# Will this change to a Trainium2 kernel pass its check?

The kernel runs 3 model parts in a row (granite350, mixerl, yuan) on the 8 cores of one Trainium2 chip. It is written with Tile and Bass and kept as a source tree under src/, which a build step joins into one file. The check builds it, runs it in the instruction-level simulator with the race detector on, and compares the outputs with a reference. The source before the change passes.

## The change

~~~diff
--- a/src/order.py
+++ b/src/order.py
@@ -1,36 +1,36 @@
 ORDER = [
-    ("consts",), ("squares", 0), ("scales", 0), ("prepare",), ("turn", 0, 0), ("squares", 1), ("turn", 1, 1), ("project", 0), ("rotate", 0),
-    ("scales", 1), ("squares", 2), ("split", 0), ("squares", 3), ("project", 1), ("rotate", 1), ("turn", 2, 0), ("split", 1), ("others",),
-    ("scales", 2), ("peak", 0, 0), ("row", 0), ("turn", 3, 1), ("peak", 1, 0), ("project", 2), ("rotate", 2), ("row", 1), ("scales", 3),
-    ("score", 0, 0), ("value", 0, 0), ("norm", 0), ("split", 2), ("squares", 4), ("project", 3), ("rotate", 3), ("scales", 4), ("mix", 0),
-    ("peak", 2, 0), ("turn", 4, 0), ("score", 1, 0), ("value", 1, 0), ("send", 0), ("squares", 5), ("norm", 1), ("peak", 2, 1), ("mix", 1),
-    ("split", 3), ("send", 1), ("scales", 5), ("row", 2), ("project", 4), ("rotate", 4), ("score", 2, 0), ("score", 2, 1), ("value", 2, 0),
-    ("value", 2, 1), ("turn", 5, 1), ("norm", 2), ("peak", 3, 0), ("mix", 2), ("split", 4), ("resid", 0), ("peak", 3, 1), ("project", 5),
-    ("rotate", 5), ("row", 3), ("clear", 0), ("send", 2), ("rturn", 0), ("resid", 1), ("turn", 6, 0), ("peak", 4, 0), ("score", 3, 0),
-    ("score", 3, 1), ("value", 3, 0), ("value", 3, 1), ("squares", 6), ("peak", 4, 1), ("split", 5), ("rturn", 1), ("peak", 4, 2), ("resid", 2),
-    ("peak", 4, 3), ("squares", 7), ("scales", 6), ("norm", 3), ("project", 6), ("rotate", 6), ("rturn", 2), ("row", 4), ("mix", 3), ("gscale", 0),
-    ("gate", 0), ("hid", 0), ("peak", 5, 0), ("score", 4, 0), ("score", 4, 1), ("value", 4, 0), ("score", 4, 2), ("value", 4, 1), ("value", 4, 2),
-    ("send", 3), ("hturn", 0), ("scales", 7), ("peak", 5, 1), ("norm", 4), ("turn", 7, 1), ("down", 0), ("dsend", 0), ("peak", 5, 2), ("split", 6),
-    ("mix", 4), ("gscale", 1), ("gate", 1), ("hid", 1), ("peak", 5, 3), ("project", 7), ("rotate", 7), ("hturn", 1), ("row", 5), ("gscale", 2),
-    ("gate", 2), ("hid", 2), ("peak", 6, 0), ("split", 7), ("down", 1), ("dsend", 1), ("peak", 6, 1), ("send", 4), ("hturn", 2), ("peak", 6, 2),
-    ("clear", 1), ("diag", 0), ("fold", 0, 0, 0), ("fold", 0, 1, 0), ("down", 2), ("dsend", 2), ("peak", 6, 3), ("score", 5, 0), ("score", 5, 1),
-    ("value", 5, 0), ("score", 5, 2), ("value", 5, 1), ("value", 5, 2), ("norm", 5), ("clear", 2), ("clear", 3), ("add", 0), ("mstat", 0),
-    ("fold", 1, 0, 0), ("fold", 1, 1, 0), ("row", 6), ("resid", 3), ("peak", 7, 0), ("rturn", 3), ("add", 1), ("mstat", 1), ("peak", 7, 1),
-    ("resid", 4), ("mix", 5), ("peak", 7, 2), ("add", 2), ("mstat", 2), ("peak", 7, 3), ("fold", 2, 0, 0), ("fold", 2, 1, 0), ("rturn", 4),
-    ("row", 7), ("mvec",), ("gscale", 3), ("gate", 3), ("hid", 3), ("send", 5), ("score", 6, 0), ("score", 6, 1), ("value", 6, 0), ("score", 6, 2),
-    ("value", 6, 1), ("score", 6, 3), ("value", 6, 2), ("value", 6, 3), ("mcenter", 0), ("mscale", 0), ("mcenter", 1), ("mscale", 1), ("mcenter", 2),
-    ("mscale", 2), ("norm", 6), ("fold", 3, 0, 0), ("fold", 3, 1, 0), ("hturn", 3), ("mup", 0), ("mup", 1), ("mup", 2), ("down", 3), ("dsend", 3),
-    ("mix", 6), ("mdn",), ("mout",), ("resid", 5), ("gscale", 4), ("gate", 4), ("hid", 4), ("send", 6), ("fold", 4, 0, 0), ("fold", 4, 1, 0),
-    ("rturn", 5), ("score", 7, 0), ("score", 7, 1), ("value", 7, 0), ("score", 7, 2), ("value", 7, 1), ("score", 7, 3), ("value", 7, 2),
-    ("value", 7, 3), ("hturn", 4), ("fold", 5, 0, 0), ("fold", 5, 1, 0), ("norm", 7), ("down", 4), ("dsend", 4), ("add", 3), ("mix", 7), ("mprep", 0), ("mprep", 1), ("mprep", 2), ("mprep", 3),
-    ("gscale", 5), ("gate", 5), ("hid", 5), ("resid", 6), ("fold", 6, 0, 0), ("fold", 6, 1, 0), ("rturn", 6), ("hturn", 5), ("fold", 7, 0, 0),
-    ("fold", 7, 1, 0), ("send", 7), ("add", 4), ("mdev",), ("mcup", 0), ("mcup", 1), ("mrow",), ("mcor", 0), ("mcup", 2), ("mcor", 1), ("mcup", 3),
-    ("mcor", 2), ("mcor", 3), ("mcdn", 0), ("mcdn", 1), ("resid", 7), ("mcdn", 2), ("mbias",), ("madd", 0), ("rturn", 7), ("gscale", 6), ("gate", 6),
-    ("hid", 6), ("madd", 1), ("mhand", 0), ("mhand", 1), ("home", 0), ("down", 5), ("dsend", 5), ("hturn", 6), ("madd", 2), ("down", 6), ("dsend", 6),
-    ("gscale", 7), ("gate", 7), ("hid", 7), ("hturn", 7), ("down", 7), ("dsend", 7), ("home", 1), ("yscale",), ("ygate", 0), ("yrow",), ("yact", 0),
-    ("ygate", 1), ("yact", 1), ("yhid", 0), ("ygate", 2), ("yact", 2), ("yhid", 1), ("ygate", 3), ("yact", 3), ("yhid", 2), ("ygate", 4), ("yact", 4),
-    ("yhid", 3), ("ygate", 5), ("yact", 5), ("yhid", 4), ("yhid", 5), ("ydn", 0, 0), ("add", 5), ("ydn", 0, 1), ("add", 6), ("ydn", 1, 0), ("add", 7),
-    ("home", 2), ("yadd", 0, 0), ("ydn", 1, 1), ("show", 0), ("show", 1), ("show", 2), ("yadd", 0, 1), ("yadd", 1, 0), ("show", 3), ("yadd", 1, 1),
-    ("show", 4),
+    ("consts",), ("turn", 0, 0), ("squares", 0), ("scales", 0), ("clear", 0), ("clear", 1), ("clear", 2), ("prepare",), ("turn", 1, 1), ("clear", 3),
+    ("project", 0), ("squares", 1), ("turn", 2, 0), ("scales", 1), ("squares", 2), ("project", 1), ("rotate", 0), ("squares", 3), ("scales", 2),
+    ("project", 2), ("rotate", 1), ("split", 0), ("scales", 3), ("split", 1), ("rotate", 2), ("peak", 0, 0), ("split", 2), ("row", 0), ("peak", 1, 0),
+    ("turn", 3, 1), ("score", 0, 0), ("row", 1), ("peak", 2, 0), ("peak", 2, 1), ("others",), ("value", 0, 0), ("score", 1, 0), ("norm", 0),
+    ("diag", 0), ("row", 2), ("mix", 0), ("value", 1, 0), ("score", 2, 0), ("norm", 1), ("send", 0), ("score", 2, 1), ("mix", 1), ("value", 2, 0),
+    ("value", 2, 1), ("project", 3), ("norm", 2), ("send", 1), ("squares", 4), ("mix", 2), ("rotate", 3), ("turn", 4, 0), ("split", 3), ("scales", 4),
+    ("turn", 5, 1), ("send", 2), ("resid", 0), ("project", 4), ("rturn", 0), ("resid", 1), ("mvec",), ("rotate", 4), ("rturn", 1), ("squares", 5),
+    ("turn", 6, 0), ("resid", 2), ("scales", 5), ("peak", 3, 0), ("project", 5), ("rturn", 2), ("rotate", 5), ("gate", 0), ("squares", 6),
+    ("scales", 6), ("gscale", 0), ("split", 4), ("gscale", 1), ("gate", 1), ("hid", 0), ("split", 5), ("gscale", 2), ("hturn", 0), ("gate", 2),
+    ("hid", 1), ("squares", 7), ("down", 0), ("hid", 2), ("scales", 7), ("hturn", 1), ("project", 6), ("dsend", 0), ("down", 1), ("rotate", 6),
+    ("hturn", 2), ("down", 2), ("dsend", 1), ("split", 6), ("turn", 7, 1), ("dsend", 2), ("peak", 3, 1), ("add", 0), ("project", 7), ("row", 3),
+    ("rotate", 7), ("peak", 4, 0), ("add", 1), ("split", 7), ("mstat", 0), ("mstat", 1), ("score", 3, 0), ("peak", 4, 1), ("mprep", 0), ("mprep", 1),
+    ("add", 2), ("mstat", 2), ("fold", 0, 0, 0), ("value", 3, 0), ("score", 3, 1), ("mprep", 2), ("home", 0), ("mcenter", 0), ("value", 3, 1),
+    ("mcenter", 1), ("mscale", 0), ("mprep", 3), ("mscale", 1), ("norm", 3), ("fold", 0, 1, 0), ("mup", 0), ("diag", 1), ("mup", 1), ("mcenter", 2),
+    ("mix", 3), ("peak", 4, 2), ("mscale", 2), ("peak", 4, 3), ("send", 3), ("fold", 1, 0, 1), ("mup", 2), ("row", 4), ("peak", 5, 0), ("peak", 5, 1),
+    ("mdn",), ("score", 4, 0), ("score", 4, 1), ("score", 4, 2), ("value", 4, 0), ("resid", 3), ("value", 4, 1), ("value", 4, 2), ("norm", 4),
+    ("mout",), ("peak", 5, 2), ("peak", 5, 3), ("rturn", 3), ("mix", 4), ("fold", 1, 1, 1), ("send", 4), ("diag", 2), ("row", 5), ("peak", 6, 0),
+    ("peak", 6, 1), ("score", 5, 0), ("score", 5, 1), ("score", 5, 2), ("peak", 6, 2), ("value", 5, 0), ("peak", 6, 3), ("value", 5, 1),
+    ("fold", 2, 0, 1), ("value", 5, 2), ("row", 6), ("gscale", 3), ("norm", 5), ("peak", 7, 0), ("gate", 3), ("fold", 2, 1, 0), ("diag", 3),
+    ("mdev",), ("mix", 5), ("score", 6, 0), ("mcup", 0), ("hid", 3), ("send", 5), ("fold", 3, 0, 0), ("mcup", 1), ("mrow",), ("mbias",), ("mcup", 2),
+    ("fold", 3, 1, 0), ("diag", 4), ("mcor", 0), ("mcor", 1), ("mcup", 3), ("hturn", 3), ("value", 6, 0), ("mcor", 2), ("peak", 7, 1), ("mcor", 3),
+    ("down", 3), ("mcdn", 0), ("dsend", 3), ("mcdn", 1), ("mcdn", 2), ("resid", 4), ("resid", 5), ("score", 6, 1), ("madd", 0), ("add", 3),
+    ("mhand", 0), ("rturn", 4), ("rturn", 5), ("value", 6, 1), ("score", 6, 2), ("madd", 1), ("score", 6, 3), ("peak", 7, 2), ("mhand", 1),
+    ("value", 6, 2), ("value", 6, 3), ("norm", 6), ("peak", 7, 3), ("fold", 4, 0, 1), ("mix", 6), ("madd", 2), ("send", 6), ("row", 7), ("gscale", 4),
+    ("gscale", 5), ("fold", 4, 1, 1), ("gate", 4), ("hid", 4), ("diag", 5), ("fold", 5, 0, 0), ("gate", 5), ("fold", 5, 1, 0), ("diag", 6),
+    ("hturn", 4), ("hid", 5), ("score", 7, 0), ("score", 7, 1), ("down", 4), ("dsend", 4), ("resid", 6), ("hturn", 5), ("value", 7, 0),
+    ("value", 7, 1), ("score", 7, 2), ("score", 7, 3), ("down", 5), ("rturn", 6), ("value", 7, 2), ("dsend", 5), ("value", 7, 3), ("norm", 7),
+    ("fold", 6, 0, 1), ("mix", 7), ("send", 7), ("yscale",), ("add", 4), ("fold", 6, 1, 0), ("diag", 7), ("home", 1), ("gscale", 6),
+    ("fold", 7, 0, 1), ("gate", 6), ("fold", 7, 1, 0), ("hid", 6), ("ygate", 0), ("yrow",), ("ygate", 1), ("yact", 0), ("yact", 1), ("yhid", 0),
+    ("ygate", 2), ("yact", 2), ("yhid", 1), ("ygate", 3), ("yact", 3), ("yhid", 2), ("ygate", 4), ("yact", 4), ("yhid", 3), ("ygate", 5), ("yact", 5),
+    ("yhid", 4), ("yhid", 5), ("hturn", 6), ("ydn", 0, 0), ("ydn", 0, 1), ("ydn", 1, 0), ("yadd", 0, 0), ("ydn", 1, 1), ("yadd", 0, 1), ("add", 5),
+    ("down", 6), ("yadd", 1, 0), ("dsend", 6), ("resid", 7), ("rturn", 7), ("yadd", 1, 1), ("add", 6), ("gate", 7), ("gscale", 7), ("hid", 7),
+    ("hturn", 7), ("down", 7), ("dsend", 7), ("add", 7), ("home", 2), ("show", 0), ("show", 1), ("show", 2), ("show", 3), ("show", 4),
 ]
 
~~~

## Review

The diff reorders the ORDER list in src/order.py and changes the third argument of several fold entries from 0 to 1, for example ("fold", 1, 0, 1). Where do the source files define the steps named fold, diag, clear, add and home, and who reads ORDER?

~~~text
$ grep -rnE 'ORDER|def .*(fold|diag|clear|add|home|others|mvec|gscale)|"(fold|diag|clear|add|home|others|mvec)"' src
src/schedule.py:7:    "consts": consts.emit, "clear": consts.clear, "home": outputs.send, "show": outputs.show,
src/schedule.py:8:    "prepare": prepare.fold, "others": prepare.others, "squares": scales.squares, "scales": scales.scales,
src/schedule.py:12:    "gscale": ffn.scales, "gate": ffn.gate, "hid": ffn.hidden, "hturn": ffn.turn, "down": ffn.down, "dsend": ffn.send_parts, "add": granite_finish.add,
src/schedule.py:13:    "mvec": mixer_prepare.spread, "mstat": norm.stats, "mcenter": norm.center, "mscale": norm.scale, "mup": tokens.up, "mdn": tokens.down,
src/schedule.py:17:    "diag": fold.diagonals, "fold": fold.fold, "yscale": gate.scales, "yrow": gate.rows, "ygate": gate.gate, "yact": gate.activate, "yhid": gate.hidden,
src/schedule.py:27:    for what, *args in order.ORDER:
src/common/kit.py:17:    k.fold = nc.alloc_semaphore("fold")
src/common/consts.py:26:def clear(k, i, at, left):
src/order.py:1:ORDER = [
src/order.py:3:    ("scales", 1), ("squares", 2), ("split", 0), ("squares", 3), ("project", 1), ("rotate", 1), ("turn", 2, 0), ("split", 1), ("others",),
src/order.py:9:    ("rotate", 5), ("row", 3), ("clear", 0), ("send", 2), ("rturn", 0), ("resid", 1), ("turn", 6, 0), ("peak", 4, 0), ("score", 3, 0),
src/order.py:16:    ("clear", 1), ("diag", 0), ("fold", 0, 0, 0), ("fold", 0, 1, 0), ("down", 2), ("dsend", 2), ("peak", 6, 3), ("score", 5, 0), ("score", 5, 1),
src/order.py:17:    ("value", 5, 0), ("score", 5, 2), ("value", 5, 1), ("value", 5, 2), ("norm", 5), ("clear", 2), ("clear", 3), ("add", 0), ("mstat", 0),
src/order.py:18:    ("fold", 1, 0, 0), ("fold", 1, 1, 0), ("row", 6), ("resid", 3), ("peak", 7, 0), ("rturn", 3), ("add", 1), ("mstat", 1), ("peak", 7, 1),
src/order.py:19:    ("resid", 4), ("mix", 5), ("peak", 7, 2), ("add", 2), ("mstat", 2), ("peak", 7, 3), ("fold", 2, 0, 0), ("fold", 2, 1, 0), ("rturn", 4),
src/order.py:20:    ("row", 7), ("mvec",), ("gscale", 3), ("gate", 3), ("hid", 3), ("send", 5), ("score", 6, 0), ("score", 6, 1), ("value", 6, 0), ("score", 6, 2),
src/order.py:22:    ("mscale", 2), ("norm", 6), ("fold", 3, 0, 0), ("fold", 3, 1, 0), ("hturn", 3), ("mup", 0), ("mup", 1), ("mup", 2), ("down", 3), ("dsend", 3),
src/order.py:23:    ("mix", 6), ("mdn",), ("mout",), ("resid", 5), ("gscale", 4), ("gate", 4), ("hid", 4), ("send", 6), ("fold", 4, 0, 0), ("fold", 4, 1, 0),
src/order.py:25:    ("value", 7, 3), ("hturn", 4), ("fold", 5, 0, 0), ("fold", 5, 1, 0), ("norm", 7), ("down", 4), ("dsend", 4), ("add", 3), ("mix", 7), ("mprep", 0), ("mprep", 1), ("mprep", 2), ("mprep", 3),
src/order.py:26:    ("gscale", 5), ("gate", 5), ("hid", 5), ("resid", 6), ("fold", 6, 0, 0), ("fold", 6, 1, 0), ("rturn", 6), ("hturn", 5), ("fold", 7, 0, 0),
src/order.py:27:    ("fold", 7, 1, 0), ("send", 7), ("add", 4), ("mdev",), ("mcup", 0), ("mcup", 1), ("mrow",), ("mcor", 0), ("mcup", 2), ("mcor", 1), ("mcup", 3),
src/order.py:29:    ("hid", 6), ("madd", 1), ("mhand", 0), ("mhand", 1), ("home", 0), ("down", 5), ("dsend", 5), ("hturn", 6), ("madd", 2), ("down", 6), ("dsend", 6),
src/order.py:30:    ("gscale", 7), ("gate", 7), ("hid", 7), ("hturn", 7), ("down", 7), ("dsend", 7), ("home", 1), ("yscale",), ("ygate", 0), ("yrow",), ("yact", 0),
src/order.py:32:    ("yhid", 3), ("ygate", 5), ("yact", 5), ("yhid", 4), ("yhid", 5), ("ydn", 0, 0), ("add", 5), ("ydn", 0, 1), ("add", 6), ("ydn", 1, 0), ("add", 7),
src/order.py:33:    ("home", 2), ("yadd", 0, 0), ("ydn", 1, 1), ("show", 0), ("show", 1), ("show", 2), ("yadd", 0, 1), ("yadd", 1, 0), ("show", 3), ("yadd", 1, 1),
src/granite350/finish.py:4:def add(k, t, at, left):
src/granite350/prepare.py:3:def fold(k, at, left):
src/granite350/prepare.py:19:def others(k, at, left):
src/mixerl/channels.py:82:def add_bias(k, at, left):
src/mixerl/finish.py:3:def add(k, i, at, left):
src/yuan/down.py:22:def add(k, i, h, at, left):
src/yuan/fold.py:5:def diagonals(k, c, at, left):
src/yuan/fold.py:15:def fold(k, c, h, on_pe, at, left):
~~~

The grep showed that src/schedule.py maps diag and fold to src/yuan/fold.py lines 5 and 15, that fold takes on_pe as its third argument, and that the old list held diag only for 0. What do diagonals and fold touch, and which branch does on_pe select?

~~~text
$ cat -n src/yuan/fold.py | sed -n '1,60p'
1	from src.common import banks, columns, pe as group
2	from src.common.isa import A, F
3	from src.yuan.config import HIDDEN, STAGES
4	HALF = HIDDEN // 2
5	def diagonals(k, c, at, left):
6	    nc, m = k.nc, k.t
7	    pe, act, dve, pool = at
8	    nc.gpsimd.wait_ge(*left["columns"])
9	    if "diagonals read" in left:
10	        nc.gpsimd.wait_ge(*left["diagonals read"])
11	    for q in range(2):
12	        nc.gpsimd.tensor_scalar(out=m.y_dg[:, q], in0=m.ident[:], scalar1=columns.col(k, "y_g", 8 * q + c), scalar2=None, op0=A.mult).then_inc(k.pool, 1)
13	    left["diagonals", c] = (k.pool, pool + 2)
14	    return pe, act, dve, pool + 2
15	def fold(k, c, h, on_pe, at, left):
16	    nc, m = k.nc, k.t
17	    pe, act, dve, pool = at
18	    for engine in (nc.tensor,) if on_pe else (nc.scalar, nc.vector):
19	        engine.wait_ge(*left["diagonals", c] if on_pe else left["columns"])
20	        engine.wait_ge(k.load[f"w{c}"], 128)
21	    for i in range(2):
22	        n, a = 4 * c + 2 * h + i, h * HIDDEN + i * HALF
23	        w, second, part = m.y_w[:, c, a : a + HALF], m.y_stage[:, c % STAGES, a : a + HALF], m.y_fold[:, i]
24	        if on_pe:
25	            bank = banks.take(k, left)
26	            b = k.banks[bank][:, 0:HALF]
27	            group.product(nc, b, [(m.y_dg[:, 0], w), (m.y_dg[:, 1], second)]).then_inc(k.pe, 1)
28	            pe += 1
29	            engine, copy = (nc.scalar, nc.scalar.copy) if i == 0 else (nc.vector, nc.vector.tensor_copy)
30	            engine.wait_ge(k.pe, pe)
31	            if n > 0:
32	                engine.wait_ge(k.fold, n)
33	            copy(w, b).then_inc(k.fold, 1)
34	            banks.give(left, bank, (k.fold, n + 1))
35	            left["diagonals read"] = (k.pe, pe)
36	        else:
37	            if n > 1:
38	                nc.scalar.wait_ge(k.fold, n - 1)
39	            nc.scalar.activation(out=part, in_=w, func=F.Copy, scale=columns.col(k, "y_g", c)).then_inc(k.act, 1)
40	            act += 1
41	            nc.vector.wait_ge(k.act, act)
42	            if n > 0:
43	                nc.vector.wait_ge(k.fold, n)
44	            nc.vector.scalar_tensor_tensor(out=w, in0=second, scalar=columns.col(k, "y_g", 8 + c), in1=part, op0=A.mult, op1=A.add).then_inc(k.fold, 1)
45	    return pe, act, dve, pool
~~~

The fold lines show that on_pe makes PE read y_dg, y_w and y_stage, and that pool writes y_dg; k.fold rises in the order n, 4*c+2*h+i. The diff also moves clear 0 to 3 near the front. What does clear in src/common/consts.py write and which waits does it take?

~~~text
$ cat -n src/common/consts.py | sed -n '1,60p'
1	from src.common.isa import A
2	FAR = -(2.0**100)
3	def emit(k, at, left):
4	    nc, t = k.nc, k.t
5	    pe, act, dve, pool = at
6	    nc.vector.memset(t.half[:], -0.5).then_inc(k.dve, 1)
7	    nc.vector.memset(t.ones[:], 1.0).then_inc(k.dve, 1)
8	    nc.vector.memset(t.neg[:], FAR).then_inc(k.dve, 1)
9	    nc.vector.wait_ge(k.dve, dve + 2)
10	    nc.vector.tensor_copy(t.onesb[:], t.ones[:]).then_inc(k.dve, 1)
11	    nc.vector.wait_ge(k.dve, dve + 3)
12	    nc.vector.tensor_copy(t.negb[:], t.neg[:]).then_inc(k.dve, 1)
13	    nc.gpsimd.wait_ge(k.dve, dve + 4)
14	    nc.gpsimd.affine_select(out=t.ident[:], in_=t.onesb[:], pattern=[[-1, 128]], compare_op=A.is_equal, fill=0.0, base=0, channel_multiplier=1).then_inc(k.pool, 1)
15	    nc.gpsimd.wait_ge(k.dve, dve + 5)
16	    nc.gpsimd.affine_select(out=t.mask[:], in_=t.negb[:], pattern=[[1, 128]], compare_op=A.is_gt, fill=0.0, base=0, channel_multiplier=-1).then_inc(k.pool, 1)
17	    for h in range(2):
18	        nc.gpsimd.affine_select(out=t.mask_t[:, h], in_=t.negb[:], pattern=[[-1, 128]], compare_op=A.is_gt, fill=0.0, base=0, channel_multiplier=1).then_inc(k.pool, 1)
19	    nc.vector.memset(t.g_k[64:128, :], 0.0).then_inc(k.dve, 1)
20	    nc.vector.memset(t.g_q[64:128], 0.0).then_inc(k.dve, 1)
21	    nc.vector.wait_ge(k.dve, dve + 6)
22	    nc.vector.memset(t.g_k[64:65, :], 1.0).then_inc(k.dve, 1)
23	    nc.vector.memset(t.g_v[:, :, 64:65], 1.0).then_inc(k.dve, 1)
24	    left["ident"], left["masks"], left["operands"] = (k.pool, pool + 1), (k.pool, pool + 4), (k.dve, dve + 9)
25	    return pe, act, dve + 9, pool + 4
26	def clear(k, i, at, left):
27	    k.nc.vector.memset((k.t.g_yall0, k.t.g_yall1, k.t.g_yall2, k.t.m_yall)[i][:], 0.0).then_inc(k.dve, 1)
28	    k.nc.gpsimd.wait_ge(k.dve, at[2] + 1)
29	    return at[0], at[1], at[2] + 1, at[3]
~~~

The fold lines name y_dg, y_fold, y_stage, y_w, k.fold and the key diagonals. Where in src are these tiles placed, loaded and read, and which other lines wait on k.fold or use the same bytes?

~~~text
$ grep -rnE 'y_dg|y_fold|y_stage|y_w\b|k\.fold|STAGES|diagonals|w\{c\}|HIDDEN =' src
src/schedule.py:17:    "diag": fold.diagonals, "fold": fold.fold, "yscale": gate.scales, "yrow": gate.rows, "ygate": gate.gate, "yact": gate.activate, "yhid": gate.hidden,
src/common/kit.py:17:    k.fold = nc.alloc_semaphore("fold")
src/common/arena.py:9:YUAN_W = {"y_w": ((8, 1376), BF), "y_wd": ((6, 2048), BF), "y_stage": ((3, 1376), BF), "y_fold": ((2, 344), F32), "y_dg": ((2, 128), BF)}
src/common/arena.py:24:JUNK = {"y_w": YUAN_W["y_w"], "g_junk": ((1024,), BF)}
src/granite350/config.py:6:HIDDEN = 256
src/yuan/config.py:3:HIDDEN = 688
src/yuan/config.py:5:STAGES = 3
src/yuan/gate.py:31:    nc.tensor.wait_ge(k.fold, 32)
src/yuan/gate.py:36:        group.product(nc, k.banks[b][0:n, 0:TOKENS], [(m.y_w[:, r, c : c + n], m.y_g[:, r, 0:P].bitcast(BF)) for r in range(8)]).then_inc(k.pe, 1)
src/yuan/plan.py:2:from src.yuan.config import BLOCKS, HIDDEN, STAGES
src/yuan/plan.py:5:SETS = {**{f"w{c}": 8 for c in range(8)}, "wd": 24}
src/yuan/plan.py:10:        for half, to, row in ((0, m.y_w[:, c], c * P), (1, m.y_stage[:, c % STAGES], 1024 + c * P)):
src/yuan/plan.py:12:                ready = (k.fold, 4 * (c - STAGES) + 2 * i + 2) if half and c >= STAGES else None
src/yuan/plan.py:14:                    out.append((f"w{c}", ready, to[:, i * HIDDEN + a : i * HIDDEN + a + HIDDEN // 2], k.ins[n][row : row + P, a : a + HIDDEN // 2]))
src/yuan/fold.py:3:from src.yuan.config import HIDDEN, STAGES
src/yuan/fold.py:5:def diagonals(k, c, at, left):
src/yuan/fold.py:9:    if "diagonals read" in left:
src/yuan/fold.py:10:        nc.gpsimd.wait_ge(*left["diagonals read"])
src/yuan/fold.py:12:        nc.gpsimd.tensor_scalar(out=m.y_dg[:, q], in0=m.ident[:], scalar1=columns.col(k, "y_g", 8 * q + c), scalar2=None, op0=A.mult).then_inc(k.pool, 1)
src/yuan/fold.py:13:    left["diagonals", c] = (k.pool, pool + 2)
src/yuan/fold.py:19:        engine.wait_ge(*left["diagonals", c] if on_pe else left["columns"])
src/yuan/fold.py:20:        engine.wait_ge(k.load[f"w{c}"], 128)
src/yuan/fold.py:23:        w, second, part = m.y_w[:, c, a : a + HALF], m.y_stage[:, c % STAGES, a : a + HALF], m.y_fold[:, i]
src/yuan/fold.py:27:            group.product(nc, b, [(m.y_dg[:, 0], w), (m.y_dg[:, 1], second)]).then_inc(k.pe, 1)
src/yuan/fold.py:32:                engine.wait_ge(k.fold, n)
src/yuan/fold.py:33:            copy(w, b).then_inc(k.fold, 1)
src/yuan/fold.py:34:            banks.give(left, bank, (k.fold, n + 1))
src/yuan/fold.py:35:            left["diagonals read"] = (k.pe, pe)
src/yuan/fold.py:38:                nc.scalar.wait_ge(k.fold, n - 1)
src/yuan/fold.py:43:                nc.vector.wait_ge(k.fold, n)
src/yuan/fold.py:44:            nc.vector.scalar_tensor_tensor(out=w, in0=second, scalar=columns.col(k, "y_g", 8 + c), in1=part, op0=A.mult, op1=A.add).then_inc(k.fold, 1)
~~~

The grep shows y_dg and y_fold placed from src/common/arena.py line 9, y_w also in JUNK at line 24, and stage reloads gated by k.fold in src/yuan/plan.py line 12. Clear zeroes g_yall0 to g_yall2 and m_yall. Which tiles share bytes with these in arena.py?

~~~text
$ cat -n src/common/arena.py | sed -n '1,80p'
1	from types import SimpleNamespace
2	from src.common.isa import BANK, BF, F32, P
3	CONSTS = {
4	    "ident": ((128,), BF), "mask": ((128,), BF), "mask_t": ((2, 128), BF), "ones": ((128,), F32), "neg": ((128,), F32),
5	    "half": ((8,), F32), "onesb": ((128,), BF), "negb": ((128,), BF), "rows": ((128,), BF), "cols": ((45,), F32), "colb": ((16,), BF),
6	}
7	GRANITE_W = {"g_wo": ((8, 128), BF), "g_wgu": ((8, 512), BF), "g_wd": ((2, 1024), BF)}
8	MIXER_W = {"m_wtu": ((3, 512), BF), "m_wtd": ((4, 384), BF), "m_wup": ((8, 512), BF), "m_wdn": ((4, 1024), BF), "m_row": ((3, 128), BF), "m_vec": ((3, 128), BF)}
9	YUAN_W = {"y_w": ((8, 1376), BF), "y_wd": ((6, 2048), BF), "y_stage": ((3, 1376), BF), "y_fold": ((2, 344), F32), "y_dg": ((2, 128), BF)}
10	KEPT = {
11	    "m_bs": ((3, 6), F32), "m_bg": ((3, 8, 6), F32), "g_yall0": ((3, 1024), BF), "g_yall1": ((2, 1024), BF), "g_yall2": ((3, 1024), BF), "m_yall": ((3, 1024), BF),
12	    "g_y": ((8, 128), BF), "m_y": ((3, 128), BF), "g_part": ((3, 1024), BF), "g_parts": ((3, 8, 128), BF),
13	}
14	GRANITE_FRONT = {
15	    "g_x": ((8, 1024), BF), "g_wqkv": ((8, 256), BF), "g_gain": ((8,), BF), "g_ga": ((8,), F32), "g_cs": ((8, 2, 32), BF), "g_rstd": ((8,), F32), "g_xt": ((3, 8, 128), BF), "g_ss": ((8,), F32), "g_csr": ((3, 2, 32), F32), "g_t1": ((3, 2, 32), F32), "g_t2": ((3, 2, 32), F32),
16	    "g_qk": ((3, 192), BF), "g_q": ((8, 2, 128), BF), "g_k": ((1024,), BF), "g_v": ((8, 66), BF), "g_nmx": ((2, 2), F32),
17	    "g_nm": ((2,), BF), "g_p": ((8, 2, 128), BF), "g_rs": ((2,), F32), "g_mixn": ((128,), BF),
18	}
19	GRANITE_FFN = {
20	    "g_xs": ((8, 128), BF), "g_mix": ((8, 128), BF), "g_mixg": ((3, 8, 128), BF), "g_x1n": ((8, 128), F32), "g_x1b": ((2, 128), BF),
21	    "g_junk1": ((8, 128), BF), "g_x1": ((8, 65), F32), "g_x1g": ((3, 8, 65), F32), "g_hr": ((8,), F32), "g_cc": ((8,), F32),
22	    "g_th": ((256,), F32), "g_tmp": ((256,), F32), "g_hid": ((2, 256), BF), "g_hidt": ((2, 128), BF),
23	}
24	JUNK = {"y_w": YUAN_W["y_w"], "g_junk": ((1024,), BF)}
25	MIXER = {
26	    "m_h2g": ((8, 210), F32), "m_h": ((3, 128), F32), "m_hb": ((3, 128), BF), "m_u": ((4, 128), BF), "m_mv": ((3, 2), F32), "m_rs": ((3,), F32), "m_sh": ((3,), F32),
27	    "m_x2": ((3, 128), F32), "m_xb": ((3, 128), BF), "m_h2t": ((210,), F32), "m_hid": ((4, 384), BF), "m_srow": ((512,), BF), "m_bcol": ((4,), F32),
28	    "m_rh": ((2, 3), BF), "m_nm": ((3,), BF), "m_nrow": ((384,), BF), "m_rows": ((384,), F32), "m_junk": ((2, 128), BF), "y_t": ((130,), F32), "y_g": ((8, 130), F32),
29	    "m_parts": ((3, 8, 128), BF),
30	}
31	MIXER_PART = {"m_part": ((3, 1024), BF)}
32	MIXER_PRE = {"m_h2g": MIXER["m_h2g"], "m_pre": ((2, 384), F32)}
33	YUAN = {
34	    "y_hr": ((2,), F32), "y_r": ((2,), F32), "y_rh": ((2, 2), BF), "y_rows": ((256,), F32), "y_gh": ((3, 256), F32), "y_th": ((3, 256), F32),
35	    "y_hid": ((6, 256), BF),
36	}
37	YUAN_PARTS = {"y_part": ((4, 1024), BF), "y_parts": ((4, 8, 128), BF)}
38	YUAN_OUT = {"y_yall0": ((2, 8, 128), BF), "y_yall1": ((2, 8, 128), BF), "y_y": ((2, 2, 128), BF)}
39	LAYOUT = [
40	    ("consts", CONSTS, None), ("granite_w", GRANITE_W, None), ("mixer_w", MIXER_W, None), ("yuan_w", YUAN_W, None), ("kept", KEPT, None),
41	    ("junk", JUNK, "yuan_w"), ("front", GRANITE_FRONT, None), ("ffn", GRANITE_FFN, None), ("mixer", MIXER, "front"), ("mixer_part", MIXER_PART, "front"), ("mixer_pre", MIXER_PRE, "front"), ("yuan", {**MIXER, **YUAN}, "front"), ("yuan_out", YUAN_OUT, "front"),
42	    ("yuan_parts", YUAN_PARTS, "mixer_w"),
43	]
44	SIZE = {BF: 2, F32: 4}
45	def bytes_of(shape, dtype):
46	    n = SIZE[dtype]
47	    for d in shape:
48	        n *= d
49	    return (n + 31) // 32 * 32
50	def offsets():
51	    base, end, out = {}, 0, {}
52	    for region, tensors, on in LAYOUT:
53	        at = base[region] = end if on is None else base[on]
54	        for name, (shape, dtype) in tensors.items():
55	            out[name] = at
56	            at += bytes_of(shape, dtype)
57	        end = max(end, at)
58	    return out, end
59	def slab_of(nc):
60	    return nc.sbuf_tensor("slab", [P, offsets()[1] // 4], F32)
61	def open_slab(nc):
62	    table, size = offsets()
63	    start = nc.sbuf_base - size
64	    assert start % 32 == 0
65	    return SimpleNamespace(
66	        **{name: nc.alloc_sbuf_tensor_at(name, [P, *shape], dtype, offset=start + table[name])
67	           for name, (shape, dtype) in {name: x for _, tensors, _ in LAYOUT for name, x in tensors.items()}.items()})
68	def open_banks(nc):
69	    return [nc.alloc_psum_tensor(f"bank{i}", [P, BANK], F32) for i in range(8)]
~~~

The grep on the fold tiles shows fold waiting for k.load, for k.fold counts, and for the columns key or, with on_pe, the diagonals key. Which order function drives the ORDER entries, and how does src/schedule.py thread the counts and the left dictionary?

~~~text
$ cat -n src/schedule.py | sed -n '1,60p'
1	from src import order, outputs
2	from src.common import consts, stream
3	from src.granite350 import attend, ffn, finish as granite_finish, front, output, plan as granite_plan, prepare, scales
4	from src.mixerl import channels, finish as mixer_finish, norm, plan as mixer_plan, prepare as mixer_prepare, tokens
5	from src.yuan import down, fold, gate, plan as yuan_plan
6	STEPS = {
7	    "consts": consts.emit, "clear": consts.clear, "home": outputs.send, "show": outputs.show,
8	    "prepare": prepare.fold, "others": prepare.others, "squares": scales.squares, "scales": scales.scales,
9	    "turn": front.turn, "project": front.project, "rotate": front.rotate, "split": front.split,
10	    "peak": attend.peak, "row": attend.row, "score": attend.score, "value": attend.value, "norm": attend.norm, "mix": attend.mix,
11	    "send": output.send_mix, "resid": output.residual, "rturn": output.turn,
12	    "gscale": ffn.scales, "gate": ffn.gate, "hid": ffn.hidden, "hturn": ffn.turn, "down": ffn.down, "dsend": ffn.send_parts, "add": granite_finish.add,
13	    "mvec": mixer_prepare.spread, "mstat": norm.stats, "mcenter": norm.center, "mscale": norm.scale, "mup": tokens.up, "mdn": tokens.down,
14	    "mout": tokens.hand_out, "mprep": channels.prepare, "mdev": channels.deviations, "mrow": channels.rows, "mcup": channels.up, "mcor": channels.correct,
15	    "mbias": channels.add_bias, "mcdn": channels.down,
16	    "madd": mixer_finish.add, "mhand": mixer_finish.hand_over,
17	    "diag": fold.diagonals, "fold": fold.fold, "yscale": gate.scales, "yrow": gate.rows, "ygate": gate.gate, "yact": gate.activate, "yhid": gate.hidden,
18	    "ydn": down.down, "yadd": down.add,
19	}
20	def run(k):
21	    for load in granite_plan.loads(k):
22	        stream.issue(k, load)
23	    stream.trickle(k, mixer_plan.loads(k) + yuan_plan.loads(k), 500)
24	    left = {"free": tuple((b, (k.pe, 0)) for b in range(8))}
25	    left["junk"], left["rotation"] = (k.act, 0), (k.dve, 0)
26	    at = (0, 0, 0, 0)
27	    for what, *args in order.ORDER:
28	        at = STEPS[what](k, *args, at, left)
~~~

arena.py shows g_yall0 to m_yall in the kept region without overlay, g_junk lying over the start of y_wd, and the mixer tiles overlaying the front tiles. Which waits guard the loads of y_w, y_stage and y_wd in src/yuan/plan.py, found by the earlier grep?

~~~text
$ cat -n src/yuan/plan.py | sed -n '1,40p'
1	from src.common.isa import P
2	from src.yuan.config import BLOCKS, HIDDEN, STAGES
3	ALL = ("core_a", "core_b", "hbm")
4	SPEC = {"yuan_w_gate": (None, ALL), "yuan_w_up": (None, ALL), "yuan_w_down": (ALL, None)}
5	SETS = {**{f"w{c}": 8 for c in range(8)}, "wd": 24}
6	def loads(k):
7	    m = k.t
8	    out = []
9	    for c in range(8):
10	        for half, to, row in ((0, m.y_w[:, c], c * P), (1, m.y_stage[:, c % STAGES], 1024 + c * P)):
11	            for i, n in enumerate(("yuan_w_gate", "yuan_w_up")):
12	                ready = (k.fold, 4 * (c - STAGES) + 2 * i + 2) if half and c >= STAGES else None
13	                for a in (0, HIDDEN // 2):
14	                    out.append((f"w{c}", ready, to[:, i * HIDDEN + a : i * HIDDEN + a + HIDDEN // 2], k.ins[n][row : row + P, a : a + HIDDEN // 2]))
15	    for j, (a, n) in enumerate(BLOCKS):
16	        out += [("wd", None, m.y_wd[0:n, j, b : b + 512], k.ins["yuan_w_down"][a : a + n, b : b + 512]) for b in range(0, 2048, 512)]
17	    return out
~~~

src/schedule.py lines 23 to 28 show trickle, the free bank list kept in left, and the counts threaded through at. Where are banks.take, banks.give, trickle and columns.col defined, and where are the junk, rotation and free keys set?

~~~text
$ grep -rnE '"columns"|"junk"|"rotation"|"free"|def (take|give|col|trickle|issue|wait|product)|banks\.(take|give)|mixer_free|left\[|in left|left\.(get|pop)' src
src/outputs.py:10:    sends = [(left["y0", t], slots(kept(k)[g][:, t - a]), m.g_y[:, t], k.y0_in[g]) for t in range(a, b)]
src/outputs.py:12:        sends += [(left["y1", i], slots(m.m_yall[:, i]), m.m_y[:, i], k.y1_in) for i in range(3)]
src/schedule.py:24:    left = {"free": tuple((b, (k.pe, 0)) for b in range(8))}
src/schedule.py:25:    left["junk"], left["rotation"] = (k.act, 0), (k.dve, 0)
src/common/parts.py:26:    banks.give(left, pair[0], (k.dve, dve + 1))
src/common/parts.py:27:    banks.give(left, pair[1], (k.act, act + 1))
src/common/parts.py:32:def collect(k, ring, q, at, left):
src/common/parts.py:35:    bank = banks.take(k, left)
src/common/parts.py:38:    left["parts read", ring, q] = (k.pe, at[0] + 1)
src/common/parts.py:43:        k.nc.gpsimd.wait_ge(*left["parts read", ring, q])
src/common/arena.py:41:    ("junk", JUNK, "yuan_w"), ("front", GRANITE_FRONT, None), ("ffn", GRANITE_FFN, None), ("mixer", MIXER, "front"), ("mixer_part", MIXER_PART, "front"), ("mixer_pre", MIXER_PRE, "front"), ("yuan", {**MIXER, **YUAN}, "front"), ("yuan_out", YUAN_OUT, "front"),
src/common/banks.py:1:def take(k, left):
src/common/banks.py:2:    (bank, ready), *rest = left["free"]
src/common/banks.py:3:    left["free"] = tuple(rest)
src/common/banks.py:6:def give(left, bank, ready):
src/common/banks.py:7:    left["free"] += ((bank, ready),)
src/common/stream.py:2:def issue(k, load):
src/common/stream.py:8:def trickle(k, loads, pause):
src/common/consts.py:24:    left["ident"], left["masks"], left["operands"] = (k.pool, pool + 1), (k.pool, pool + 4), (k.dve, dve + 9)
src/common/columns.py:13:def col(k, name, i=0):
src/common/pe.py:1:def product(nc, out, pairs):
src/granite350/output.py:6:    nc.gpsimd.wait_ge(*left["mix", t])
src/granite350/output.py:14:    bank = banks.take(k, left)
src/granite350/output.py:27:    banks.give(left, bank, (k.dve, dve + 1))
src/granite350/output.py:28:    left["x1", t], left["mix read", t] = (k.dve, dve + 2), (k.pe, pe + 1)
src/granite350/output.py:33:    bank = banks.take(k, left)
src/granite350/output.py:35:    nc.tensor.wait_ge(*left["x1", t])
src/granite350/output.py:37:    nc.scalar.wait_ge(*left["columns"])
src/granite350/output.py:40:    banks.give(left, bank, (k.act, act + 1))
src/granite350/output.py:46:        nc.gpsimd.wait_ge(*left["mix read", t])
src/granite350/front.py:7:    bank = left["front", t] = banks.take(k, left)
src/granite350/front.py:9:    nc.tensor.wait_ge(*left["ident"])
src/granite350/front.py:15:        left["x turned", t] = (k.dve, dve + 1)
src/granite350/front.py:19:    left["x turned", t] = (k.act, act + 1)
src/granite350/front.py:24:    qkv = k.banks[left["front", t]][:, 0:256]
src/granite350/front.py:26:    nc.tensor.wait_ge(*left["x turned", t])
src/granite350/front.py:27:    for folded in left["w_qkv"]:
src/granite350/front.py:30:    nc.gpsimd.wait_ge(*left["rstd", t])
src/granite350/front.py:32:        nc.gpsimd.wait_ge(*left["bank read", t - SLOTS])
src/granite350/front.py:35:    left["projected", t], left["scaled tables", t] = (k.pe, pe + 1), (k.pool, pool + 1)
(201 lines in all)
~~~

plan.py line 12 makes stage reloads wait for k.fold; only some of the bank lines were shown. Three hazards are open: y_dg rewritten by diag 1, 4 and 6 with no fresh reader wait, m_pre over m_h, k.fold order. Does the race detector order two writes of one engine?

~~~text
$ grep -rnE 'same engine|one engine|own engine|program order|in order|race detector|same queue|pipelin' docs
(library or docs, not printed)
~~~

By arena.py lines 25 to 32, m_pre lies over m_h, m_hb and m_u, while the diff moves mprep 0 to 2 ahead of mcenter 0, and mprep 3 after mcenter 1 but ahead of mup 0. Which lines write and read m_pre, m_h, m_hb, m_u and m_h2g, and in which step functions?

~~~text
$ grep -rnE 'm_pre|m_h2g|m\.m_hb|m\.m_h\b|m\.m_u\b|m_h2t|m_part\b|def (prepare|deviations|up|down|stats|center|scale|hand_out|spread)' src
src/common/parts.py:9:def spread(k, ring, q, at, pair, left, ready, scale=None):
src/common/arena.py:26:    "m_h2g": ((8, 210), F32), "m_h": ((3, 128), F32), "m_hb": ((3, 128), BF), "m_u": ((4, 128), BF), "m_mv": ((3, 2), F32), "m_rs": ((3,), F32), "m_sh": ((3,), F32),
src/common/arena.py:27:    "m_x2": ((3, 128), F32), "m_xb": ((3, 128), BF), "m_h2t": ((210,), F32), "m_hid": ((4, 384), BF), "m_srow": ((512,), BF), "m_bcol": ((4,), F32),
src/common/arena.py:31:MIXER_PART = {"m_part": ((3, 1024), BF)}
src/common/arena.py:32:MIXER_PRE = {"m_h2g": MIXER["m_h2g"], "m_pre": ((2, 384), F32)}
src/common/rms.py:9:def scale(k, at, sums, out, eps, landed):
src/common/pe.py:12:def spread(nc, out, tiles, ident):
src/granite350/ffn.py:4:def scales(k, t, at, left):
src/granite350/ffn.py:46:def down(k, t, at, left):
src/granite350/scales.py:12:def scales(k, t, at, left):
src/mixerl/tokens.py:4:def up(k, i, at, left):
src/mixerl/tokens.py:13:        mm = nc.tensor.matmul(b[:, j * P : j * P + P], lhsT=m.m_wtu[:, i, j * P : j * P + P], rhs=m.m_hb[:, i], start=i + j == 0, stop=(i, j) == (TILES - 1, 3))
src/mixerl/tokens.py:19:        nc.scalar.activation(out=m.m_u[:, j], in_=b[:, j * P : j * P + P], func=F.Gelu_apprx_tanh, bias=columns.col(k, "b_tu", j)).then_inc(k.act, 1)
src/mixerl/tokens.py:23:def down(k, at, left):
src/mixerl/tokens.py:32:            mm = nc.tensor.matmul(b[:, i * P : i * P + P], lhsT=m.m_wtd[:, j, i * P : i * P + P], rhs=m.m_u[:, j], start=i + j == 0, stop=(i, j) == (TILES - 1, 3))
src/mixerl/tokens.py:42:        nc.vector.bn_stats(out=m.m_h2t[:, 192 + 6 * i : 198 + 6 * i], in_=m.m_x2[:, i]).then_inc(k.dve, 1)
src/mixerl/tokens.py:46:def hand_out(k, at, left):
src/mixerl/tokens.py:49:    to = m.m_h2t[:, 0:192].bitcast(BF)
src/mixerl/tokens.py:62:    exchange.gather(k, m.m_h2g[:], m.m_h2t[:], k.h2_in)
src/mixerl/norm.py:4:def stats(k, i, at, left):
src/mixerl/norm.py:12:def center(k, i, at, left):
src/mixerl/norm.py:22:    nc.vector.scalar_tensor_tensor(out=m.m_h[:, i], in0=m.g_y[:, i], scalar=mean, in1=m.m_vec[:, 0], op0=A.subtract, op1=A.mult).then_inc(k.dve, 1)
src/mixerl/norm.py:26:def scale(k, i, at, left):
src/mixerl/norm.py:30:    nc.vector.scalar_tensor_tensor(out=m.m_hb[:, i], in0=m.m_h[:, i], scalar=m.m_rs[:, i : i + 1], in1=m.m_vec[:, 1], op0=A.mult, op1=A.add).then_inc(k.dve, 1)
src/mixerl/channels.py:4:def prepare(k, j, at, left):
src/mixerl/channels.py:22:def up(k, j, at, left):
src/mixerl/channels.py:28:        nc.tensor.matmul(b, lhsT=m.m_wup[:, r, j * P : j * P + P], rhs=m.m_h2g[:, r, 0:192].bitcast(BF), start=r == 0, stop=False)
src/mixerl/channels.py:30:def deviations(k, at, left):
src/mixerl/channels.py:35:        nc.vector.bn_aggr(out=m.m_mv[:, i], in_=m.m_h2g[:, :, 192 + 6 * i : 198 + 6 * i]).then_inc(k.dve, 1)
src/mixerl/channels.py:67:    b, pre = k.banks[bank][:, 0 : TILES * P], m.m_pre[:, j % 2]
src/mixerl/channels.py:88:def down(k, i, at, left):
src/mixerl/prepare.py:2:def spread(k, at, left):
src/yuan/down.py:4:def down(k, i, h, at, left):
src/yuan/gate.py:4:def scales(k, at, left):
~~~

The m_pre grep shows m_pre used at src/mixerl/channels.py line 67, not which function holds it. The docs grep pointed to docs/trainium-docs/engines/04-gpsimd-engine.md line 145 for unwaited Pool pairs. Diag 5 and diag 6 rewrite y_dg with fold 5 and gate 5 between; are two unwaited Pool writes a race?

~~~text
$ cat -n docs/trainium-docs/engines/04-gpsimd-engine.md | sed -n '105,165p'
(library or docs, not printed)
~~~

04-gpsimd-engine.md lines 133 to 145 say that in raw Bass the next Pool instruction may begin before the previous one has completed, and that the simulator reports a pair left without the wait; the pair described there is write then read, across Q7 cores. For diag 5 and diag 6 in the new order, does lib/concourse say that two unwaited writes on one engine also race?

~~~text
$ grep -rnE 'WAW|[Ww]rite.after.[Ww]rite|same.engine|two writes|unwaited|(race|Race).*(engine|write|order)' lib/concourse
(library or docs, not printed)
~~~

The lib lines did not show the rule for two unwaited writes on one engine. Open points are that rule, the gate 5 code and the mixer overlay on the front tiles. With diag 5 and diag 6 rewriting y_dg so close together, what does the check report?

## Verdict

1. The change reorders ORDER, sets on_pe for both halves of fold 1 and 4 and for one half of 2, 6 and 7, and adds diag 1 to 7. Before, diag 0 alone wrote y_dg and no fold read it.
2. k.fold: lines 31-33 and 42-44 of src/yuan/fold.py wait for n before raising to n+1, and the new folds stay in order of n. Closed. Stage reloads (src/yuan/plan.py:12) wait for the same counts. Closed.
3. Readers of y_dg: each diag wanted by a PE fold precedes it; diag 2, 3, 5 and 7 wait for the last PE reader (lines 9-10, 35). Closed.
4. Writes of y_dg: diag 5 is unread, since both halves of fold 5 have on_pe 0. Diag 6 rewrites the same bytes on gpsimd and waits only for columns and for the older read by fold 4. Between them stand fold 5, which uses no gpsimd, and gate 5, which was not read.
5. The Pool page says that in raw Bass a Pool instruction may begin before the previous one has completed; its example is a write then a read. src/common/consts.py:21-22 waits between two vector writes of g_k, so the detector likely counts such pairs. The rule itself stayed unread. This weighs most: data race.
6. Mixer tiles over front tiles, and the early clears' remote side, remain open, judged less likely to fire.

Forecast: data race.

## The check

~~~text
tile_stack_granite350_mixerl_yuan.py: 38 modules, 1252 lines
E   concourse.bass_interp.WorkerRaceCondition: Worker process crashed during simulation: 1 (exit code 1), 4 (exit code 1), 6 (exit code 1), 8 (exit code 1)
E   Worker 1 raised bass_rust.RaceCondition: Single-core race (core 0)
E   WRITE(timed_kernel/y_dg_118) without proper synchronization with prior op WRITE(timed_kernel/y_dg_118) which is Pool instruction #70, but this WRITE is only synchronized with Pool instructions through #68.
E   Prior Instruction I-3430 :  PL TensorScalarPtr wait:S[pe]>=169 out=[dt.bfloat16@timed_kernel/y_dg_118_set:[[256, 128], [1, 128]]] in=[dt.bfloat16@timed_kernel/ident_94_set:[[128, 128], [1, 128]], dt.float32@timed_kernel/cols_103_set+17:[[45, 128], [1, 1]]] op0=AluOpType.mult reverse0=False op1=AluOpType.bypass reverse1=False apply_transpose=False is_tensor_scalar_addr=False is_scalar_tensor_tensor=False is_tensor_tensor_scan=False negate_second_output=False  update:S[pool]++1 layer=timed_kernel
E   Current Instruction I-3482 :  PL TensorScalarPtr wait:S[pe]>=169 out=[dt.bfloat16@timed_kernel/y_dg_118_set:[[256, 128], [1, 128]]] in=[dt.bfloat16@timed_kernel/ident_94_set:[[128, 128], [1, 128]], dt.float32@timed_kernel/cols_103_set+18:[[45, 128], [1, 1]]] op0=AluOpType.mult reverse0=False op1=AluOpType.bypass reverse1=False apply_transpose=False is_tensor_scalar_addr=False is_scalar_tensor_tensor=False is_tensor_tensor_scan=False negate_second_output=False  update:S[pool]++1 layer=timed_kernel
E   Prior WRITE AP: PhysicalAccessPattern(ap=[[256, 128], [1, 128]], offset=0, dtype=dt.bfloat16, dynamic_ap_info=None, memref='timed_kernel/y_dg_118', memsetref='timed_kernel/y_dg_118_set', shape_register=None, bass_ap=None)
E   Current WRITE AP: PhysicalAccessPattern(ap=[[256, 128], [1, 128]], offset=0, dtype=dt.bfloat16, dynamic_ap_info=None, memref='timed_kernel/y_dg_118', memsetref='timed_kernel/y_dg_118_set', shape_register=None, bass_ap=None)
E   Shadow view of prior WRITE:297
E   Shadow view of current WRITE:297
E   Prior Instruction Traceback:
E     File "test_sim_stack_granite350_mixerl_yuan.py", line 1161, in test_tile_stack_granite350_mixerl_yuan
E       _rtest()
E     File "test_sim_stack_granite350_mixerl_yuan.py", line 867, in test_tile_stack_granite350_mixerl_yuan
E       _ret = tile_stack_granite350_mixerl_yuan_kernel(tc, ins, outs)
E     File "src/main.py:16, in tile_stack_granite350_mixerl_yuan_kernel
E       schedule__run(k)
E     File "src/schedule.py:28, in schedule__run
E       at = schedule__STEPS[what](k, *args, at, left)
E     File "src/yuan/fold.py:12, in yuan_fold__diagonals
E       nc.gpsimd.tensor_scalar(out=m.y_dg[:, q], in0=m.ident[:], scalar1=common_columns__col(k, "y_g", 8 * q + c), scalar2=None, op0=common_isa__A.mult).then_inc(k.pool, 1)
E   Current Instruction Traceback:
E     File "test_sim_stack_granite350_mixerl_yuan.py", line 1161, in test_tile_stack_granite350_mixerl_yuan
E       _rtest()
E     File "test_sim_stack_granite350_mixerl_yuan.py", line 867, in test_tile_stack_granite350_mixerl_yuan
E       _ret = tile_stack_granite350_mixerl_yuan_kernel(tc, ins, outs)
E     File "src/main.py:16, in tile_stack_granite350_mixerl_yuan_kernel
E       schedule__run(k)
E     File "src/schedule.py:28, in schedule__run
E       at = schedule__STEPS[what](k, *args, at, left)
E     File "src/yuan/fold.py:12, in yuan_fold__diagonals
E       nc.gpsimd.tensor_scalar(out=m.y_dg[:, q], in0=m.ident[:], scalar1=common_columns__col(k, "y_g", 8 * q + c), scalar2=None, op0=common_isa__A.mult).then_inc(k.pool, 1)
E   caused by RuntimeError: in instruction I-3482: OpDebugInfo(OpDebugInfoData { op_name: None, tensorizer_id: None, filename: Some("tile_stack_granite350_mixerl_yuan.py"), lineno: Some(994), bass_funcname: Some("yuan_fold__diagonals"), kernel_name: Some("test_tile_stack_granite350_mixerl_yuan:timed_kernel"), 
E   (The other workers' errors are in this exception's `raised`, and on stderr.)
1 failed
~~~

## Finding the cause

The check reports Pool write against Pool write of y_dg, prior column 17 and current column 18 of cols, both behind pe 169, at src/yuan/fold.py line 12. Grep earlier placed col at src/common/columns.py line 13; which diag entries do columns 17 and 18 stand for?

~~~text
$ cat -n src/common/columns.py | sed -n '1,40p'
1	from src.common.isa import BF
2	ROWS = {"g_m": 0, "b_tu": 1, "b_td": 5, "b_up": 8, "y_g": 12, "g_c": 28, "b_c": 36, "g_own": 44}
3	COUNT = 45
4	def turn(k, bank, at):
5	    nc, m = k.nc, k.t
6	    pe, act, dve, pool = at
7	    turned = bank[:].bitcast(BF)[:, 0:COUNT]
8	    nc.tensor.transpose(turned, m.rows[0:COUNT, :], m.ident[0:COUNT, 0:COUNT]).then_inc(k.pe, 1)
9	    nc.vector.wait_ge(k.pe, pe + 1)
10	    nc.vector.tensor_copy(m.cols[:], turned).then_inc(k.dve, 1)
11	    nc.vector.tensor_copy(m.colb[:], turned[:, ROWS["g_c"] : ROWS["g_c"] + 16]).then_inc(k.dve, 1)
12	    return pe + 1, act, dve + 2, pool
13	def col(k, name, i=0):
14	    return k.t.cols[:, ROWS[name] + i : ROWS[name] + i + 1]
~~~

columns.py line 2 puts y_g at column 12, so column 17 is diag 5 and column 18 is diag 6, which names the pair. The patch records the pool count of each diag as the one that the next diag waits for, unless a later PE read replaces it. Does the check then pass?

The message names two Pool writes of y_dg at src/yuan/fold.py line 12. Their scalars are columns 17 and 18 of cols, and y_g starts at column 12, so the writers are diag 5 and diag 6. The prior write is Pool instruction 70, while the current one is synchronized with Pool only through 68. The change leaves both halves of fold 5 at on_pe 0, so no PE product reads diag 5 and lines 9, 10 and 35 leave diag 6 waiting for the same old read, pe 169 in both instructions, from fold 4. The added entries ("diag", 5) and ("diag", 6), with on_pe 0 for fold 5 between them, set it off. Line 13 gave the next diag no count of the previous writes to wait for.

~~~diff
--- a/src/yuan/fold.py
+++ b/src/yuan/fold.py
@@ -10,7 +10,7 @@
         nc.gpsimd.wait_ge(*left["diagonals read"])
     for q in range(2):
         nc.gpsimd.tensor_scalar(out=m.y_dg[:, q], in0=m.ident[:], scalar1=columns.col(k, "y_g", 8 * q + c), scalar2=None, op0=A.mult).then_inc(k.pool, 1)
-    left["diagonals", c] = (k.pool, pool + 2)
+    left["diagonals", c] = left["diagonals read"] = (k.pool, pool + 2)
     return pe, act, dve, pool + 2
 def fold(k, c, h, on_pe, at, left):
     nc, m = k.nc, k.t
~~~

Each diag now waits for the previous diag's two writes, or for a PE read that itself waited for them. The wait names an earlier Pool count, so it cannot block for ever. The check likely passes; an open risk is an unread overlay of mixer tiles on front tiles.

~~~text
tile_stack_granite350_mixerl_yuan.py: 38 modules, 1252 lines
Relative error of output 0 in the simulator: 1.579e-03
Relative error of output 1 in the simulator: 3.446e-03
Relative error of output 2 in the simulator: 4.530e-03
1 passed
~~~

## Why

In src/yuan/fold.py each diag writes y_dg on gpsimd. The change adds diag 5 and diag 6 and leaves both halves of fold 5 at on_pe 0, so no PE product reads diag 5. The two printed writes both wait for pe 169, and the detector raised RaceCondition: the prior write is Pool instruction 70, the current one is synchronized with Pool only through 68. With each diag's k.pool count recorded under "diagonals read", the check passed. The printed message names only this pair and the patch covers every diag. Carry away: diag 6's rewrite of y_dg raced while its waits stopped short of diag 5's writes and held once it waited for their count; the source before the change had one diag and no rewrite.

Read before the verdict: src/yuan/fold.py:1-60, src/common/consts.py:1-60, src/common/arena.py:1-80, src/schedule.py:1-60, src/yuan/plan.py:1-40, docs/trainium-docs/engines/04-gpsimd-engine.md:105-165.
